# Will this change to a Trainium2 kernel pass its check?

The kernel runs 3 model parts in a row (jina, sd15, granite350) on the 8 cores of one Trainium2 chip. It is written with Tile and Bass and kept as a source tree under src/, which a build step joins into one file. The check builds it, runs it in the instruction-level simulator with the race detector on, and compares the outputs with a reference. The source before the change passes.

## The change

~~~diff
--- a/src/common/consts.py
+++ b/src/common/consts.py
@@ -25,11 +25,12 @@
     ])
 def make(k):
     c = k.const
-    with Section(k, "consts", c.eye_f, c.eye, c.ones, *c.eps.values()) as s:
+    with Section(k, "consts", c.eye_f, c.eye, *c.eps.values()) as s:
+        d = s.dve(k.dve.memset(c.ones[:], 1.0))
+        s.out(s.DVE, d, c.ones)
         for t in c.raw:
             d = s.dve(k.dve.memset(t[:], 0.0))
             s.out(s.DVE, d, t)
-        s.dve(k.dve.memset(c.ones[:], 1.0))
         for e, t in c.eps.items():
             s.dve(k.dve.memset(t[:], e))
         s.dve(k.dve.tensor_copy(out=c.eye[:], in_=c.eye_f[:]))
--- a/src/common/stream.py
+++ b/src/common/stream.py
@@ -3,10 +3,12 @@
         self.k = k
         self.rings = {"sp": [k.tc.alloc_semaphore(f"load_sp{i}") for i in range(10)], "act": [k.tc.alloc_semaphore(f"load_act{i}") for i in range(6)]}
         self.turn = {"sp": 0, "act": 0}
-    def load(self, name, loads, queue="sp"):
+    def load(self, name, loads, queue="sp", after=None):
         ring, done, total, own = self.rings[queue], {}, {}, {}
         engine = {"sp": self.k.sp, "act": self.k.act}[queue]
         with self.k.tc.tile_critical(name=name, done=done):
+            if after is not None:
+                engine.keepalive_nop([engine.lower_ap(after[:])])
             for tensor, dst, src in loads:
                 if tensor.name not in own:
                     own[tensor.name] = ring[self.turn[queue] % len(ring)], tensor
@@ -18,6 +20,8 @@
                 engine.dma_start(out=dst, in_=src).then_inc(sem, 16)
                 total[sem] = total.get(sem, 0) + 16
             last = {}
+            if after is not None:
+                last[own[loads[0][0].name][0]] = [after]
             for sem, tensor in own.values():
                 last.setdefault(sem, []).append(tensor)
             for sem, tensors in last.items():
--- /dev/null
+++ b/src/common/warm.py
@@ -0,0 +1,8 @@
+from src.common.section import Section
+def warm(k, bank, n):
+    ones = k.const.ones
+    with Section(k, "warm", ones, bank) as s:
+        for _ in range(n):
+            last = k.pe.matmul(bank[:, 0:512], lhsT=ones[:], rhs=ones[:].unsqueeze(1).to_broadcast([128, 4, 128]), start=True, stop=True)
+        s.pe(last)
+
--- a/src/granite/attend.py
+++ b/src/granite/attend.py
@@ -42,10 +42,14 @@
         p = s.act(k.act.activation(out=t.p_new[:], in_=new, func=ACT.Exp, scale=SCALE))
         k.pe.wait_ge(s.ACT, a)
         n = s.pe(mm.acc(k, sums, ((c.ones[:, 0:64], t.pt[:, parity].rearrange("p b h -> p (b h)")) for parity in range(2))))
-        for i in range(PAIRS):
-            b, h = divmod(i, KV)
-            at = HEADS * b + 4 * h
-            last = mm.acc(k, mix[:, at : at + 4], ((t.values[i // 16][:, i % 16, 64 * x : 64 * x + 64], t.pt[:, x, b, 4 * h : 4 * h + 4]) for x in range(2)))
+        for x in range(2):
+            for i in range(PAIRS):
+                b, h = divmod(i, KV)
+                at = HEADS * b + 4 * h
+                last = k.pe.matmul(
+                    mix[:, at : at + 4], lhsT=t.values[i // 16][:, i % 16, 64 * x : 64 * x + 64], rhs=t.pt[:, x, b, 4 * h : 4 * h + 4],
+                    start=x == 0 and i == 0, stop=x == 1, skip_group_check=True,
+                )
         _normalize(k, s, n, p, s.pe(last), mix, sums)
 def _maxima(k, s, at, turned, rows):
     t = k.granite
--- a/src/granite/load.py
+++ b/src/granite/load.py
@@ -6,14 +6,12 @@
     return [(part, part[:], src[:, STEP * i : STEP * i + STEP, :]) for i, part in enumerate(parts)]
 def _weight(k, w, name):
     return w, w[:], k.ins[f"granite350_w_{name}"][:, :].rearrange(TILED, p=128)
-def past_keys(k):
-    k.stream.load("g_load_keys", _past(k, "k", k.granite.past))
-def projections(k):
+def past_keys(k, after):
+    k.stream.load("g_load_keys", _past(k, "k", k.granite.past), after=after)
+def past_values(k, after):
+    k.stream.load("g_load_values", _past(k, "v", k.granite.values), after=after)
+def weights(k, names, after):
     t = k.granite
-    k.stream.load("g_load_qkv", [_weight(k, w, x) for w, x in ((t.wq, "q"), (t.wk, "k"), (t.wv, "v"), (t.wo, "o"))])
-def past_values(k):
-    k.stream.load("g_load_values", _past(k, "v", k.granite.values))
-def feed(k):
-    t = k.granite
-    k.stream.load("g_load_feed", [_weight(k, w, x) for w, x in ((t.w_gate, "gate"), (t.w_up, "up"), (t.w_down, "down"))])
+    tensors = {"q": t.wq, "k": t.wk, "v": t.wv, "o": t.wo, "gate": t.w_gate, "up": t.w_up, "down": t.w_down}
+    k.stream.load("g_load_w", [_weight(k, tensors[x], x) for x in names], after=after)
 
--- a/src/jina/attend.py
+++ b/src/jina/attend.py
@@ -21,11 +21,11 @@
     slots = p.part.slots
     return [SimpleNamespace(p=p, i=i, slot=slot, c=c, b=(first + 3 * i + c) % 2) for i, slot in enumerate(slots) for c in range(3)]
 def scores(k, u, bank):
-    t, b, eye = k.jina, u.b, k.const.eye
+    t, b = k.jina, u.b
     rows = slice(64, 128) if u.c == 1 else slice(0, 64)
     q, key = (t.q_c, t.k_c) if u.c == 2 else (t.q_ab, t.k_ab)
     both = lambda ap: ap.rearrange("p (a j) -> p a j", a=2)
-    with Section(k, "j_scores", q, key, t.bias[u.c], t.s[b], t.low[b], t.sum[b], t.inv[b], eye) as s:
+    with Section(k, "j_scores", q, key, t.bias[u.c], t.s[b], t.low[b]) as s:
         for lo, hi in ((0, 512), (512, 768)):
             last = k.pe.matmul(bank[:, lo:hi], lhsT=q[rows, 128 * u.slot : 128 * u.slot + 128], rhs=key[rows, lo:hi], start=True, stop=True)
         n = s.pe(last)
@@ -37,16 +37,15 @@
         s.out(s.DVE, d, bank)
         k.act.wait_ge(s.DVE, d)
         a = s.act(k.act.activation(out=t.p[b][:], in_=t.s[b][:], func=ACT.Exp, bias=t.low[b][:], scale=-1.0, accum_out=t.sum[b][:]))
-        s.out(s.ACT, a, t.p[b])
-        k.dve.wait_ge(s.ACT, a)
+        s.out(s.ACT, a, t.p[b], t.sum[b])
+def turn(k, u):
+    t, b, b4, b5 = k.jina, u.b, k.ps.b4, k.ps.b5
+    with Section(k, "j_turn", t.pt[b], t.sum[b], t.inv[b], k.const.eye) as s:
+        at = lambda j: slice(128 * j, 128 * j + 128)
         d = s.dve(k.dve.reciprocal(out=t.inv[b][:], in_=t.sum[b][:]))
         k.dve.wait_ge(s.DVE, d)
-        d = s.dve(k.dve.tensor_scalar(out=t.diag[b][:], in0=eye[:], scalar1=t.inv[b][:], scalar2=None, op0=ALU.mult))
-        s.out(s.DVE, d, t.diag[b])
-def turn(k, u):
-    t, b, b4, b5 = k.jina, u.b, k.ps.b4, k.ps.b5
-    with Section(k, "j_turn", t.pt[b]) as s:
-        at = lambda j: slice(128 * j, 128 * j + 128)
+        d = s.dve(k.dve.tensor_scalar(out=t.diag[b][:], in0=k.const.eye[:], scalar1=t.inv[b][:], scalar2=None, op0=ALU.mult))
+        k.pe.wait_ge(s.DVE, d)
         for j in range(4):
             last = mm.turn(k, b4[:, at(j)], t.p[b][:, at(j)], t.diag[b][:])
         n = s.pe(last)
--- a/src/jina/plan.py
+++ b/src/jina/plan.py
@@ -14,6 +14,7 @@
         _feed(p, r)
     t.xo = r.place("j_xo", [96, D])
     t.xo_t = r.place("j_xo_t", [128, TILES, 96], F32)
+    t.y_s = r.place("s_y", [32, 640])
     return t
 def _attention(t, r):
     t.x = [r.place(f"j_x{i}", [128, D]) for i in range(6)]
--- a/src/jina/qkv.py
+++ b/src/jina/qkv.py
@@ -2,13 +2,14 @@
 from src.common import mm, vectors
 from src.common.section import Section
 ACT, ALU = mybir.ActivationFunctionType, mybir.AluOpType
+def turn(k):
+    t = k.jina
+    with Section(k, "j_turn_x", *t.x, t.x_t, k.const.eye, k.ps.P0, k.ps.P1) as s:
+        _turn(k, s)
 def project(k):
-    t, ps, eye = k.jina, k.ps, k.const.eye
-    used = (*t.x, t.x_t, t.wq, t.wk, t.wv, t.k_ab, t.k_c, t.q_ab, t.q_c, t.v, eye, k.const.vec[0], ps.P0, ps.P1, ps.b4, ps.b5, ps.b6, ps.b7)
+    t, ps = k.jina, k.ps
+    used = (t.x_t, t.wq, t.wk, t.wv, t.k_ab, t.k_c, t.q_ab, t.q_c, t.v, k.const.vec[0], ps.P0, ps.P1, ps.b4, ps.b5, ps.b6, ps.b7)
     with Section(k, "j_qkv", *used) as s:
-        free = _turn(k, s)
-        for sem, at in free[-2:]:
-            k.pe.wait_ge(sem, at)
         _project(k, s)
 def _turn(k, s):
     t, free = k.jina, []
@@ -26,7 +27,6 @@
         else:
             k.dve.wait_ge(s.PE, n)
             free.append((s.DVE, s.dve(k.dve.tensor_copy(out=dst, in_=src))))
-    return free
 def _features(k, ps, w, lo, hi, n):
     t = k.jina
     for a in range(0, n, 512):
--- a/src/schedule.py
+++ b/src/schedule.py
@@ -1,5 +1,6 @@
 from src.common import consts, exchange, ffn, norm, rows_out, vectors
 from src.common.ctx import Ctx
+from src.common.warm import warm
 from src.granite import attend as g_attend
 from src.granite import config as granite
 from src.granite import feed as g_feed
@@ -44,16 +45,18 @@
     consts.load_own(k)
     vectors.load(k, name(jina.VECTORS)[:3], "act")
     ffn.table(k, ffn.LOGS)
+    warm(k, k.ps.b7, 10)
     vectors.load(k, name(jina.VECTORS)[3:], "sp")
     k.dve.memset(k.jina.wo_c[64:128], 0.0)
     j_load.own(k)
     s_load.memory(k)
     vectors.load(k, name(sd15.VECTORS + granite.VECTORS), "sp")
-    s_load.weights(k)
+    s_load.attention(k)
     g_keys.shift_table(k)
     j_attend.bias_tiles(k)
     for p in (k.jina.crit, k.jina.rest):
         k.dve.memset(p.mix[:], 0.0)
+    j_qkv.turn(k)
     vectors.make(k, 0, k.ps.b7)
     j_qkv.project(k)
 def _jina(k):
@@ -62,41 +65,40 @@
     a, b, c = j_attend.scores, j_attend.turn, j_attend.mix
     u = j_attend.units(crit, 0) + j_attend.units(rest, 3)
     a(k, u[0], ps.P0), a(k, u[1], ps.P1), b(k, u[0]), a(k, u[2], ps.P0), c(k, u[0])
-    b(k, u[1]), a(k, u[3], ps.P1), c(k, u[1]), b(k, u[2]), c(k, u[2])
+    b(k, u[1]), c(k, u[1]), b(k, u[2]), c(k, u[2])
     exchange.scatter(k, crit.mix_in[:], crit.mix[:])
     j_mixer.own_rows(k)
-    b(k, u[3]), a(k, u[4], ps.P0), c(k, u[3])
+    a(k, u[3], ps.P0), b(k, u[3]), a(k, u[4], ps.P0), c(k, u[3])
+    s_load.feed(k, crit.mix_in)
     j_mixer.project(k, crit)
-    b(k, u[4]), a(k, u[5], ps.P0)
     norm.layer(k, j_mixer.job(k, crit, "a"))
     exchange.gather(k, crit.all[:], crit.x1_b[:].rearrange(FLAT))
     ffn.table(k, ffn.TANH)
     j_mixer.add_bias(k, crit)
-    c(k, u[4]), b(k, u[5]), a(k, u[6], ps.P0), c(k, u[5]), b(k, u[6]), a(k, u[7], ps.P0), c(k, u[6])
+    b(k, u[4]), a(k, u[5], ps.P0), c(k, u[4]), b(k, u[5]), a(k, u[6], ps.P0), c(k, u[5])
     banks = (ps.P1[:, 0:512], 0), (ps.P1[:, 512:1024], 1), (ps.b6[:], 2)
     ffn.whole(k, j_mixer.net(k, crit), (ps.P1, ps.b6), banks)
     ffn.table(k, ffn.LOGS)
     exchange.scatter(k, crit.sums[:], crit.all[:])
-    b(k, u[7]), a(k, u[8], ps.P0), c(k, u[7]), b(k, u[8]), c(k, u[8])
-    g_load.past_keys(k)
-    g_load.projections(k)
+    b(k, u[6]), a(k, u[7], ps.P0), c(k, u[6]), b(k, u[7]), a(k, u[8], ps.P0), c(k, u[7])
+    vectors.make(k, 1, ps.b4)
     j_mixer.total(k, crit)
     norm.layer(k, j_mixer.job(k, crit, "m"))
 def _sd15(k):
     t, ps, rest = k.sd15, k.ps, k.jina.rest
     every, sums = t.all[:, :, 0:160], t.sums[:, :, 0:160]
+    b, c, u = j_attend.turn, j_attend.mix, j_attend.units(rest, 3)
     net = j_mixer.net(k, rest)
-    vectors.make(k, 1, ps.b4)
-    g_keys.rotation(k)
     norm.layer(k, s_own.first_job(k, k.jina.crit.y_t))
     exchange.gather(k, every, t.h[:].rearrange(FLAT))
+    b(k, u[5]), c(k, u[5])
     exchange.scatter(k, rest.mix_in[:], rest.mix[:])
     s_own.residual(k, k.jina.crit.y_t)
     s_memory.make(k)
-    rows_out.turn(k, k.jina.crit.y_t, k.jina.crit.y, 6, 32, ps.P0)
+    g_keys.rotation(k)
     s_own.scores(k)
+    g_load.past_keys(k, t.qk)
     j_mixer.project(k, rest)
-    g_load.feed(k)
     s_own.values(k)
     exchange.scatter(k, sums, every)
     norm.layer(k, j_mixer.job(k, rest, "a"))
@@ -104,47 +106,59 @@
     exchange.gather(k, t.cross[:], t.pack[:])
     s_cross.total(k)
     norm.layer(k, s_cross.job(k, "c"))
+    ffn.table(k, ffn.TANH)
     s_cross.add_bias(k, "sd15_b_co")
-    g_keys.turn(k, 0)
-    s_cross.attend(k)
+    s_cross.scores(k)
+    g_load.weights(k, "qkv", t.cross_q)
+    ffn.part_gate(k, net, 0)
+    s_cross.values(k)
+    ffn.table(k, ffn.LOGS)
     s_cross.project(k)
+    ffn.part_up(k, net, 0)
     norm.layer(k, s_cross.job(k, "m"))
     exchange.gather(k, every, t.h[:].rearrange(FLAT))
     ffn.table(k, ffn.TANH)
     s_cross.add_bias(k, "sd15_b_down")
     j_mixer.add_bias(k, rest)
-    g_load.past_values(k)
-    ffn.part_gate(k, net, 0), ffn.part_up(k, net, 0)
+    g_keys.turn(k, 0), g_keys.turn(k, 1), g_keys.turn(k, 2), g_keys.turn(k, 3)
+    g_load.weights(k, "o", t.all)
     ffn.whole(k, s_feed.net(k), (ps.P1, ps.b6, ps.b7), ((ps.b7[:], 0), (ps.P1[:, 0:512], 0), (ps.P1[:, 512:1024], 1)))
     exchange.scatter(k, sums, every)
-    ffn.part_gate(k, net, 1), ffn.part_up(k, net, 1), ffn.part_gate(k, net, 2), ffn.part_up(k, net, 2)
+    ffn.part_gate(k, net, 1), ffn.part_up(k, net, 1)
     ffn.table(k, ffn.LOGS)
+    g_load.past_values(k, t.sums)
     s_feed.total(k)
 def _granite(k):
     t, ps, rest, crit = k.granite, k.ps, k.jina.rest, k.jina.crit
     every, sums = t.all[:, :, 0:128], t.sums[:, :, 0:128]
     net = j_mixer.net(k, rest)
-    for i in range(1, 8):
-        g_keys.turn(k, i)
     g_project.start(k, k.sd15.y_t)
     norm.rms(k, g_project.job(k, "a"))
+    g_keys.turn(k, 4), g_keys.turn(k, 5)
+    g_project.project(k)
+    ffn.table(k, ffn.TANH)
+    ffn.part_gate(k, net, 2), ffn.part_up(k, net, 2)
+    g_keys.turn(k, 6), g_keys.turn(k, 7)
+    g_load.weights(k, ("gate", "up", "down"), t.prod)
     for m in range(6):
         ffn.part_down(k, net, m)
     exchange.scatter(k, rest.sums[:], rest.all[:])
+    g_attend.attend(k)
+    ffn.table(k, ffn.LOGS)
+    rows_out.turn(k, crit.y_t, crit.y, 6, 32, ps.P0)
     rows_out.send(k, "j_crit", crit.y, 32, 768, k.outs[0][0:256, :])
     rows_out.turn(k, k.sd15.y_t, k.sd15.y, 5, 32, ps.P0)
-    g_project.project(k)
-    rows_out.send(k, "s", k.sd15.y, 32, 640, k.outs[1][:, :])
-    g_attend.attend(k)
-    j_mixer.total(k, rest)
-    norm.layer(k, j_mixer.job(k, rest, "m"))
     g_feed.out_project(k)
     norm.rms(k, g_project.job(k, "m"))
     exchange.gather(k, every, t.h[:].rearrange(FLAT))
     ffn.table(k, ffn.TANH)
-    rows_out.turn(k, rest.y_t, rest.y, 6, 64, ps.P0)
+    j_mixer.total(k, rest)
     ffn.whole(k, g_feed.net(k), (ps.P1, ps.b6, ps.b7), ((ps.b6[:], 0), (ps.b7[:], 0)))
     exchange.scatter(k, sums, every)
+    ffn.table(k, ffn.LOGS)
+    norm.layer(k, j_mixer.job(k, rest, "m"))
+    rows_out.turn(k, rest.y_t, rest.y, 6, 64, ps.P0)
+    rows_out.send(k, "s", k.sd15.y, 32, 640, k.outs[1][:, :])
     rows_out.send(k, "j_rest", rest.y, 64, 768, k.outs[0][256:768, :])
     g_feed.total(k)
     rows_out.turn(k, t.y_t, t.y, 8, 16, ps.P0)
--- a/src/sd15/cross.py
+++ b/src/sd15/cross.py
@@ -27,25 +27,29 @@
     t, bank = k.sd15, k.ps.P1
     with Section(k, "s_total_own", t.sums, t.x, k.const.eye, bank) as s:
         _added(k, s, bank[:, 0:FLAT], s.pe(ffn.total(k, t.sums[:, :, 0:FLAT], bank[:, 0:FLAT])))
-def attend(k):
+def _head(ap, h):
+    return ap[:, ROWS * h : ROWS * h + ROWS]
+def scores(k):
     t, ps = k.sd15, k.ps
     one, two = ps.P1[:, 0:512], ps.P1[:, 512:1024]
-    used = (t.h, t.wcq, t.cross, t.cross_q, t.cross_mix, t.p, t.pt, *t.diag, t.low, t.neg, t.sum, t.inv, k.const.eye, ps.P1, ps.b6)
-    with Section(k, "s_cross", *used) as s:
-        head = lambda ap, h: ap[:, ROWS * h : ROWS * h + ROWS]
+    with Section(k, "s_cross", t.h, t.wcq, t.cross, t.cross_q, t.low, t.neg, t.sum, t.inv, k.const.eye, ps.P1) as s:
         for h in range(HEADS):
-            last = mm.acc(k, head(one[0:WIDTH], h), ((t.wcq[:, f, WIDTH * h : WIDTH * h + WIDTH], t.h[:, f, :]) for f in range(TILES)))
+            last = mm.acc(k, _head(one[0:WIDTH], h), ((t.wcq[:, f, WIDTH * h : WIDTH * h + WIDTH], t.h[:, f, :]) for f in range(TILES)))
         n = s.pe(last)
         k.act.wait_ge(s.PE, n)
         a = s.act(k.act.copy(out=t.cross_q[:], in_=one[0:WIDTH, 0 : HEADS * ROWS]))
         k.pe.wait_ge(s.ACT, a)
         for h in range(HEADS):
             g, j = divmod(h, 4)
-            last = k.pe.matmul(two[32 * j : 32 * j + 32, MEM * g : MEM * g + MEM], lhsT=head(t.cross_q, h), rhs=t.cross[0:WIDTH, h, 0:MEM], start=True, stop=True, tile_position=(0, 32 * j))
+            last = k.pe.matmul(two[32 * j : 32 * j + 32, MEM * g : MEM * g + MEM], lhsT=_head(t.cross_q, h), rhs=t.cross[0:WIDTH, h, 0:MEM], start=True, stop=True, tile_position=(0, 32 * j))
         n = s.pe(last)
         a, d = softmax.rows(k, s, two[:, 0 : 2 * MEM].rearrange("p (g n) -> p g n", g=2), t.p[:, :, 0:MEM], t, 2, SCALE, n)
-        k.pe.wait_ge(s.ACT, a)
-        k.pe.wait_ge(s.DVE, d)
+        s.out(s.ACT, a, t.p)
+        s.out(s.DVE, d, *t.diag)
+def values(k):
+    t, ps = k.sd15, k.ps
+    mix = ps.P1[0:WIDTH, 0 : HEADS * ROWS]
+    with Section(k, "s_cross_values", t.cross, t.cross_mix, t.p, t.pt, *t.diag, ps.P1, ps.b6) as s:
         for g in range(2):
             last = mm.turn(k, ps.b6[:, 128 * g : 128 * g + 128], t.p[:, g, 0:MEM], t.diag[g][:])
         n = s.pe(last)
@@ -53,10 +57,10 @@
         a = s.act(k.act.copy(out=t.pt[:, 0], in_=ps.b6[:, 0:256]))
         k.pe.wait_ge(s.ACT, a)
         for h in range(HEADS):
-            last = k.pe.matmul(head(one[0:WIDTH], h), lhsT=t.cross[:, h, MEM : MEM + WIDTH], rhs=t.pt[:, 0, 32 * h : 32 * h + 32], start=True, stop=True)
+            last = k.pe.matmul(_head(mix, h), lhsT=t.cross[:, h, MEM : MEM + WIDTH], rhs=t.pt[:, 0, 32 * h : 32 * h + 32], start=True, stop=True)
         n = s.pe(last)
         k.act.wait_ge(s.PE, n)
-        s.act(k.act.copy(out=t.cross_mix[:], in_=one[0:WIDTH, 0 : HEADS * ROWS]))
+        s.act(k.act.copy(out=t.cross_mix[:], in_=mix))
 def project(k):
     t, bank = k.sd15, k.ps.P1
     with Section(k, "s_project", t.wco, t.cross_mix, t.x, bank) as s:
--- a/src/sd15/load.py
+++ b/src/sd15/load.py
@@ -4,14 +4,18 @@
     loads = [(t.mem, t.mem[:], ins["sd15_mem"][:, :])]
     loads += [(w, w[:], ins[f"sd15_w_{x}"][:, :].rearrange(TILED, p=128)) for w, x in ((t.wck, "ck"), (t.wcv, "cv"))]
     k.stream.load("s_load_memory", loads)
-def weights(k):
+def _weight(k, w, x):
+    return w, w[:], k.ins[f"sd15_w_{x}"][:, :].rearrange(TILED, p=128)
+def attention(k):
     t, ins = k.sd15, k.ins
-    weight = lambda w, x: (w, w[:], ins[f"sd15_w_{x}"][:, :].rearrange(TILED, p=128))
-    down = ins["sd15_w_down"]
     k.stream.load("s_load", [
-        weight(t.wq, "q"), weight(t.wk, "k"), weight(t.wv, "v"), (t.wo, t.wo[:], ins["sd15_w_o"][:, :]),
-        weight(t.wcq, "cq"), (t.wco, t.wco[:], ins["sd15_w_co"][:, :].rearrange("(h e) c -> e h c", h=8)),
-        weight(t.w_gate, "gate"), weight(t.w_up, "up"),
+        _weight(k, t.wq, "q"), _weight(k, t.wk, "k"), _weight(k, t.wv, "v"), (t.wo, t.wo[:], ins["sd15_w_o"][:, :]),
+        _weight(k, t.wcq, "cq"), (t.wco, t.wco[:], ins["sd15_w_co"][:, :].rearrange("(h e) c -> e h c", h=8)),
+    ])
+def feed(k, after):
+    t, down = k.sd15, k.ins["sd15_w_down"]
+    k.stream.load("s_load_feed", [
+        _weight(k, t.w_gate, "gate"), _weight(k, t.w_up, "up"),
         (t.w_down, t.w_down[:, 0:2, :], down[0:256, :].rearrange(TILED, p=128)), (t.w_down, t.w_down[0:64, 2, :], down[256:320, :]),
-    ])
+    ], after=after)
 
--- a/src/sd15/plan.py
+++ b/src/sd15/plan.py
@@ -2,7 +2,7 @@
 from src.common.arena import F32
 from src.sd15.config import D, HEADS, KEYS, MEM, ROWS, TILES, WIDTH
 def place(arena, jina):
-    t = SimpleNamespace(all=jina.crit.all, sums=jina.crit.sums, big=jina.crit.big, hid=jina.crit.hid, y=jina.crit.y)
+    t = SimpleNamespace(all=jina.crit.all, sums=jina.crit.sums, big=jina.crit.big, hid=jina.crit.hid, y=jina.y_s)
     w = arena.region("sd15_weights")
     t.wcq, t.wco = w.place("s_wcq", [128, TILES, D]), w.place("s_wco", [WIDTH, HEADS, D])
     t.wq, t.wk, t.wv = (w.place(f"s_w{x}", [128, TILES, WIDTH]) for x in "qkv")
~~~

## Review

Memory placement decides which tiles share bytes, and the change adds a tile named s_y in the jina plan. How does src/common/arena.py place tiles and regions?

~~~text
$ cat -n src/common/arena.py | sed -n '1,50p'
1	from types import SimpleNamespace
2	from concourse import mybir
3	F32, BF16 = mybir.dt.float32, mybir.dt.bfloat16
4	SIZE = 207 * 1024
5	BANK = 512
6	KB = 1024
7	MAP = {
8	    "const": (0, 6),
9	    "jina_weights": (6, 27),
10	    "granite_feed": (6, 12),
11	    "jina_rows": (33, 60),
12	    "jina_attn": (93, 66),
13	    "granite_past": (93, 16),
14	    "granite_wq": (109, 16),
15	    "granite_wo": (125, 16),
16	    "granite_wkv": (141, 8),
17	    "sd15_rows": (149, 10),
18	    "sd15_weights": (159, 30),
19	    "granite_values": (159, 16),
20	    "granite_rows": (176, 13),
21	    "granite_rotation": (205, 2),
22	    "granite_keys": (189, 16),
23	    "sd15_memory": (189, 6),
24	}
25	class Region:
26	    def __init__(self, arena, start, size):
27	        self.arena, self.start, self.size, self.used = arena, start, size, 0
28	    def place(self, name, shape, dtype=BF16):
29	        nbytes = 4 if dtype == F32 else 2
30	        for n in shape[1:]:
31	            nbytes *= n
32	        at = self.used
33	        self.used = -(-(at + nbytes) // 32) * 32
34	        assert self.used <= self.size, f"{name}: {self.used} bytes, the region has {self.size}"
35	        return self.arena.nc.alloc_sbuf_tensor_at(name, list(shape), dtype, offset=self.arena.base + self.start + at)
36	class Arena:
37	    def __init__(self, nc):
38	        self.nc = nc
39	        self.base = -(-nc.sbuf_base // 32) * 32
40	        nc.alloc_sbuf_tensor("arena", [128, SIZE], mybir.dt.uint8)
41	        self.ps = SimpleNamespace()
42	        for i in range(2):
43	            setattr(self.ps, f"P{i}", nc.alloc_psum_tensor(f"P{i}", [128, 2 * BANK], F32))
44	        for i in range(4, 8):
45	            setattr(self.ps, f"b{i}", nc.alloc_psum_tensor(f"b{i}", [128, BANK], F32))
46	        self.consts = self.region("const")
47	    def region(self, name, skip=0):
48	        start, size = (int(n * KB) for n in MAP[name])
49	        assert start + size <= SIZE, name
50	        return Region(self, start + skip, size - skip)
~~~

The arena regions overlap: jina_attn 93 to 159 kB covers sd15_rows at 149 and granite_past at 93. How do the jina tiles lie in jina_rows and jina_attn, where s_y is added?

~~~text
$ cat -n src/jina/plan.py | sed -n '1,50p'
1	from types import SimpleNamespace
2	from src.common.arena import F32
3	from src.jina.config import CRIT, D, HIDDEN, REST, TILES
4	def place(arena):
5	    t = SimpleNamespace(crit=SimpleNamespace(part=CRIT), rest=SimpleNamespace(part=REST))
6	    _attention(t, arena.region("jina_attn"))
7	    w = arena.region("jina_weights")
8	    t.wo_ab, t.wo_c = (w.place(f"j_wo_{x}", [128, 4, D]) for x in ("ab", "c"))
9	    t.w_gate, t.w_up = (w.place(f"j_w_{x}", [128, TILES, HIDDEN]) for x in ("gate", "up"))
10	    t.w_down = w.place("j_w_down", [128, HIDDEN // 128, D])
11	    r = arena.region("jina_rows")
12	    for p in (t.crit, t.rest):
13	        _rows(p, r)
14	        _feed(p, r)
15	    t.xo = r.place("j_xo", [96, D])
16	    t.xo_t = r.place("j_xo_t", [128, TILES, 96], F32)
17	    return t
18	def _attention(t, r):
19	    t.x = [r.place(f"j_x{i}", [128, D]) for i in range(6)]
20	    t.x_t = r.place("j_x_t", [128, TILES, D])
21	    t.wq, t.wk, t.wv = (r.place(f"j_w{x}", [128, TILES, 192]) for x in "qkv")
22	    t.gap = r.place("j_gap", [128, 2, 640], F32)
23	    t.slope = r.place("j_slope", [128, 3], F32)
24	    t.slope_b = r.place("j_slope_b", [128, 3])
25	    t.bias = [r.place(f"j_bias{c}", [128, 2, 640], F32) for c in range(3)]
26	    t.k_ab, t.k_c = r.place("j_k_ab", [128, D]), r.place("j_k_c", [64, D])
27	    t.q_ab, t.q_c = r.place("j_q_ab", [128, 384]), r.place("j_q_c", [64, 384])
28	    t.v = r.place("j_v", [128, 6, 192])
29	    t.s = [r.place(f"j_s{i}", [128, D], F32) for i in range(2)]
30	    t.p = [r.place(f"j_p{i}", [128, D]) for i in range(2)]
31	    t.pt = [r.place(f"j_pt{i}", [128, D]) for i in range(2)]
32	    t.diag = [r.place(f"j_diag{i}", [128, 128]) for i in range(2)]
33	    t.low, t.sum, t.inv = ([r.place(f"j_{x}{i}", [128, 1], F32) for i in range(2)] for x in ("low", "sum", "inv"))
34	def _rows(p, r):
35	    n, rows = p.part.name, p.part.rows
36	    p.mix = r.place(f"j_mix_{n}", [128, 8, rows])
37	    p.mix_in = r.place(f"j_mix_in_{n}", [128, 8, rows])
38	    p.x1 = r.place(f"j_x1_{n}", [128, TILES, rows], F32)
39	    p.x1_b = r.place(f"j_x1_b_{n}", [128, TILES, rows])
40	    p.all = r.place(f"j_all_{n}", [128, 8, TILES * rows])
41	    p.sums = r.place(f"j_sums_{n}", [128, 8, TILES * rows])
42	    p.y_t = r.place(f"j_y_t_{n}", [128, TILES, rows])
43	    p.y = r.place(f"j_y_{n}", [rows, D])
44	    p.z, p.c, p.w = (r.place(f"j_{x}_{n}", [128, TILES, rows], F32) for x in "zcw")
45	    p.z_b, p.q = (r.place(f"j_{x}_{n}", [128, TILES, rows]) for x in ("z_b", "q"))
46	    p.r = r.place(f"j_r_{n}", [128, 2, rows], F32)
47	def _feed(p, r):
48	    n, rows = p.part.name, p.part.count
49	    p.big = [[r.place(f"j_f{i}{j}_{n}", [128, rows], F32) for i in range(3)] for j in range(2 if rows == 256 else 1)]
50	    p.hid = [r.place(f"j_hid{m}_{n}", [128, rows]) for m in range(3)]
~~~

The sd15 tiles in sd15_rows, sd15_weights and sd15_memory share bytes with jina and granite tiles by the map. Which tiles are they, at which sizes, and in which regions?

~~~text
$ cat -n src/sd15/plan.py | sed -n '1,30p'
1	from types import SimpleNamespace
2	from src.common.arena import F32
3	from src.sd15.config import D, HEADS, KEYS, MEM, ROWS, TILES, WIDTH
4	def place(arena, jina):
5	    t = SimpleNamespace(all=jina.crit.all, sums=jina.crit.sums, big=jina.crit.big, hid=jina.crit.hid, y=jina.crit.y)
6	    w = arena.region("sd15_weights")
7	    t.wcq, t.wco = w.place("s_wcq", [128, TILES, D]), w.place("s_wco", [WIDTH, HEADS, D])
8	    t.wq, t.wk, t.wv = (w.place(f"s_w{x}", [128, TILES, WIDTH]) for x in "qkv")
9	    t.wo = w.place("s_wo", [WIDTH, D])
10	    t.w_gate, t.w_up = (w.place(f"s_w_{x}", [128, TILES, 320]) for x in ("gate", "up"))
11	    t.w_down = w.place("s_w_down", [128, 3, D])
12	    m = arena.region("sd15_memory")
13	    t.mem, t.mem_t = m.place("s_mem", [128, 768]), m.place("s_mem_t", [128, 6, 128])
14	    t.wck, t.wcv = (m.place(f"s_wc{x}", [128, 6, WIDTH]) for x in "kv")
15	    t.pack = m.place("s_pack", [128, MEM + WIDTH])
16	    t.cross = arena.consts.place("s_cross", [128, 8, MEM + WIDTH])
17	    _rows(t, arena.region("sd15_rows"))
18	    return t
19	def _rows(t, r):
20	    t.x = r.place("s_x", [128, TILES, ROWS], F32)
21	    t.c, t.w = (r.place(f"s_{x}", [128, TILES, ROWS], F32) for x in "cw")
22	    t.h, t.q, t.z_b, t.y_t = (r.place(f"s_{x}", [128, TILES, ROWS]) for x in ("h", "q", "z_b", "y_t"))
23	    t.r = r.place("s_r", [128, 2, ROWS], F32)
24	    t.qk, t.v_t = r.place("s_qk", [WIDTH, 2 * KEYS]), r.place("s_v_t", [WIDTH, KEYS])
25	    t.v = r.place("s_v", [128, 2, WIDTH])
26	    t.p, t.pt = r.place("s_p", [128, 2, KEYS]), r.place("s_pt", [128, 2, KEYS])
27	    t.diag = [r.place(f"s_diag{i}", [128, 128]) for i in range(2)]
28	    t.low, t.neg, t.sum, t.inv = (r.place(f"s_{x}", [128, 2], F32) for x in ("low", "neg", "sum", "inv"))
29	    t.mix = r.place("s_mix", [WIDTH, KEYS])
30	    t.cross_q, t.cross_mix = (r.place(f"s_cross_{x}", [WIDTH, HEADS * ROWS]) for x in ("q", "mix"))
~~~

Which documentation lines describe done, tile_critical bodies and keepalive_nop?

~~~text
$ grep -rnE 'tile_critical|keepalive_nop|manual_schedule' docs
(library or docs, not printed)
~~~

The grep pointed to docs/trainium-docs/programming-models/02-tile.md at 118 to 176 for critical sections, done and keepalive_nop. What rules hold for done entries and tiles that the section uses?

~~~text
$ cat -n docs/trainium-docs/programming-models/02-tile.md | sed -n '112,190p'
(library or docs, not printed)
~~~

The docs lines show that, with done=, Tile holds an instruction inside a body until previous work on the tensors it accesses is over; that tensors which alloc_sbuf_tensor_at placed on shared bytes under different names are aliases, unless the kernel built the handle itself, and that Tile keeps their accesses in order at the edges of a body and in code that is in no body, even where the bytes touched differ; and that the kernel has to list true values. In src/jina/attend.py, where are t.diag, t.p, t.pt, t.v, b4 and b5 listed, and at which counts?

~~~text
$ cat -n src/jina/attend.py | sed -n '1,79p'
1	from types import SimpleNamespace
2	from concourse import mybir
3	from src.common import mm, vectors
4	from src.common.section import Section
5	ACT, ALU = mybir.ActivationFunctionType, mybir.AluOpType
6	def bias_tiles(k):
7	    t, sign = k.jina, k.const.sign
8	    with Section(k, "j_bias", t.gap, t.slope, t.slope_b, *t.bias, sign) as s:
9	        n = s.pool(k.pool.iota(t.gap[:], [[0, 2], [2, 640]], base=-512, channel_multiplier=-2, allow_small_or_imprecise_dtypes=True))
10	        k.act.wait_ge(s.POOL, n)
11	        s.act(k.act.activation(out=t.gap[:, 0, :], in_=t.gap[:, 0, :], func=ACT.Abs))
12	        a = s.act(k.act.activation(out=t.gap[:, 1, :], in_=t.gap[:, 1, :], func=ACT.Abs, bias=sign[:]))
13	        d = s.dve(k.dve.tensor_scalar(out=t.slope[:], in0=t.slope_b[:], scalar1=-1.0, scalar2=None, op0=ALU.mult))
14	        k.pool.wait_ge(s.ACT, a)
15	        k.pool.wait_ge(s.DVE, d)
16	        for c in range(3):
17	            s.pool(k.pool.tensor_scalar(out=t.bias[c][:], in0=t.gap[:], scalar1=t.slope[:, c : c + 1], scalar2=None, op0=ALU.mult))
18	def window(slot):
19	    return slice(256 - 128 * slot, 640 - 128 * slot)
20	def units(p, first):
21	    slots = p.part.slots
22	    return [SimpleNamespace(p=p, i=i, slot=slot, c=c, b=(first + 3 * i + c) % 2) for i, slot in enumerate(slots) for c in range(3)]
23	def scores(k, u, bank):
24	    t, b, eye = k.jina, u.b, k.const.eye
25	    rows = slice(64, 128) if u.c == 1 else slice(0, 64)
26	    q, key = (t.q_c, t.k_c) if u.c == 2 else (t.q_ab, t.k_ab)
27	    both = lambda ap: ap.rearrange("p (a j) -> p a j", a=2)
28	    with Section(k, "j_scores", q, key, t.bias[u.c], t.s[b], t.low[b], t.sum[b], t.inv[b], eye) as s:
29	        for lo, hi in ((0, 512), (512, 768)):
30	            last = k.pe.matmul(bank[:, lo:hi], lhsT=q[rows, 128 * u.slot : 128 * u.slot + 128], rhs=key[rows, lo:hi], start=True, stop=True)
31	        n = s.pe(last)
32	        k.dve.wait_ge(s.PE, n)
33	        d = s.dve(k.dve.tensor_tensor_reduce(
34	            out=both(t.s[b][:]), in0=both(bank[:, 0:768]), in1=t.bias[u.c][:, :, window(u.slot)],
35	            scale=-1.0, scalar=3.0e38, op0=ALU.add, op1=ALU.min, accum_out=t.low[b][:],
36	        ))
37	        s.out(s.DVE, d, bank)
38	        k.act.wait_ge(s.DVE, d)
39	        a = s.act(k.act.activation(out=t.p[b][:], in_=t.s[b][:], func=ACT.Exp, bias=t.low[b][:], scale=-1.0, accum_out=t.sum[b][:]))
40	        s.out(s.ACT, a, t.p[b])
41	        k.dve.wait_ge(s.ACT, a)
42	        d = s.dve(k.dve.reciprocal(out=t.inv[b][:], in_=t.sum[b][:]))
43	        k.dve.wait_ge(s.DVE, d)
44	        d = s.dve(k.dve.tensor_scalar(out=t.diag[b][:], in0=eye[:], scalar1=t.inv[b][:], scalar2=None, op0=ALU.mult))
45	        s.out(s.DVE, d, t.diag[b])
46	def turn(k, u):
47	    t, b, b4, b5 = k.jina, u.b, k.ps.b4, k.ps.b5
48	    with Section(k, "j_turn", t.pt[b]) as s:
49	        at = lambda j: slice(128 * j, 128 * j + 128)
50	        for j in range(4):
51	            last = mm.turn(k, b4[:, at(j)], t.p[b][:, at(j)], t.diag[b][:])
52	        n = s.pe(last)
53	        k.act.wait_ge(s.PE, n)
54	        a = s.act(k.act.copy(out=t.pt[b][:, 0:512], in_=b4[:]))
55	        for j in range(2):
56	            last = mm.turn(k, b5[:, at(j)], t.p[b][:, at(4 + j)], t.diag[b][:])
57	        n = s.pe(last)
58	        s.out(s.PE, n, t.p[b], t.diag[b])
59	        k.dve.wait_ge(s.PE, n)
60	        d = s.dve(k.dve.tensor_copy(out=t.pt[b][:, 512:768], in_=b5[:, 0:256]))
61	        s.out(s.ACT, a, b4)
62	        s.out(s.DVE, d, b5)
63	def mix(k, u):
64	    t, b, p, bank = k.jina, u.b, u.p, k.ps.b7
65	    with Section(k, "j_mix", t.v, *([k.const.vec[0], p.mix] if u.c == 2 else [])) as s:
66	        rows = slice(64, 128) if u.c == 1 else slice(0, 64)
67	        out = bank[0:64, 128:256] if u.c == 2 else bank[rows, 0:128]
68	        n = s.pe(mm.acc(k, out, ((t.v[:, j, 64 * u.c : 64 * u.c + 64], t.pt[b][:, 128 * j : 128 * j + 128]) for j in range(6))))
69	        s.out(s.PE, n, t.pt[b])
70	        if u.c < 2:
71	            return s.out(s.PE, n, bank)
72	        half = p.part.half
73	        blocks = 128 // half
74	        dst = p.mix[:, blocks * u.i : blocks * (u.i + 1), :]
75	        view = lambda rows, at: bank[0:rows, at : at + 128].rearrange("p (s i) -> p s i", i=half)
76	        k.act.wait_ge(s.PE, n)
77	        s.act(k.act.activation(out=dst[:, :, 0:half], in_=view(128, 0), func=ACT.Identity, bias=vectors.column(k, "jina_b_v", 0, 128)))
78	        a = s.act(k.act.activation(out=dst[0:64, :, half : 2 * half], in_=view(64, 128), func=ACT.Identity, bias=vectors.column(k, "jina_b_v", 1, 64)))
79	        s.out(s.ACT, a, bank)
~~~

The jina lines list t.p, t.sum and t.diag truly. The hazards are u[8]'s p in jina_attn against sd15_rows at 149 kB, and s_y's room. Which sd15 tiles does first_job in src/sd15/own.py write?

~~~text
$ cat -n src/sd15/own.py | sed -n '1,77p'
1	from types import SimpleNamespace
2	from concourse import mybir
3	from src.common import mm, softmax, vectors
4	from src.common.section import Section
5	from src.sd15.config import D, EPS, KEYS, ROWS, SCALE, TILES, WIDTH
6	ALU = mybir.AluOpType
7	def first_job(k, y0):
8	    t = k.sd15
9	    rows = y0[:, 0:TILES, :]
10	    return SimpleNamespace(
11	        z=rows, z_b=rows, src=(y0,), bank=k.ps.b6, t=t, tiles=TILES, n=ROWS, dim=D, gain="sd15_g_a", bias="sd15_b_a", eps=EPS,
12	        outs=[(t.h[:], t.h)],
13	    )
14	def residual(k, y0):
15	    t = k.sd15
16	    with Section(k, "s_residual", y0, t.x, k.const.vec[1]) as s:
17	        s.dve(k.dve.tensor_tensor(out=t.x[:], in0=y0[:, 0:TILES, :], in1=vectors.columns(k, "sd15_b_o", TILES, ROWS), op=ALU.add))
18	def _every(k):
19	    return k.sd15.all[:, :, 0 : TILES * ROWS].rearrange("p r (m i) -> p m r i", m=TILES)
20	def scores(k):
21	    t, ps, every = k.sd15, k.ps, _every(k)
22	    used = (t.all, t.wq, t.wk, t.wv, t.qk, t.v_t, t.low, t.neg, t.sum, t.inv, k.const.eye, ps.P1, ps.b6)
23	    one, two = ps.P1[:, 0:512], ps.P1[:, 512:1024]
24	    with Section(k, "s_scores", *used) as s:
25	        for i, w in enumerate((t.wq, t.wk)):
26	            last = mm.acc(k, one[0:WIDTH, KEYS * i : KEYS * i + KEYS], ((w[:, f, :], every[:, f]) for f in range(TILES)))
27	        n = s.pe(last)
28	        k.act.wait_ge(s.PE, n)
29	        a = s.act(k.act.copy(out=t.qk[:], in_=one[0:WIDTH]))
30	        n = s.pe(mm.acc(k, two[0:WIDTH, 0:KEYS], ((t.wv[:, f, :], every[:, f]) for f in range(TILES))))
31	        k.dve.wait_ge(s.PE, n)
32	        s.dve(k.dve.tensor_copy(out=t.v_t[:], in_=two[0:WIDTH, 0:KEYS]))
33	        k.pe.wait_ge(s.ACT, a)
34	        for i in range(2):
35	            last = k.pe.matmul(ps.b6[:, KEYS * i : KEYS * i + KEYS], lhsT=t.qk[:, 128 * i : 128 * i + 128], rhs=t.qk[:, KEYS : 2 * KEYS], start=True, stop=True)
36	        n = s.pe(last)
37	        a, d = softmax.rows(k, s, ps.b6[:].rearrange("p (g n) -> p g n", g=2), t.p[:], t, 2, SCALE, n)
38	        s.out(s.ACT, a, t.p)
39	        s.out(s.DVE, d, *t.diag)
40	def values(k):
41	    t, ps, every = k.sd15, k.ps, _every(k)
42	    used = (t.all, t.wo, t.v_t, t.v, t.p, t.pt, *t.diag, t.mix, k.const.eye, ps.P1, ps.b6, ps.b7)
43	    one, two = ps.P1[:, 0:512], ps.P1[:, 512:1024]
44	    with Section(k, "s_values", *used) as s:
45	        for i in range(2):
46	            last = mm.turn(k, ps.b7[:, WIDTH * i : WIDTH * i + WIDTH], t.v_t[:, 128 * i : 128 * i + 128], k.const.eye[0:WIDTH, 0:WIDTH])
47	        n = s.pe(last)
48	        k.act.wait_ge(s.PE, n)
49	        s.act(k.act.copy(out=t.v[:].rearrange("p i e -> p (i e)"), in_=ps.b7[:, 0 : 2 * WIDTH]))
50	        for i, bank in enumerate((one, two)):
51	            for g in range(2):
52	                last = mm.turn(k, bank[:, 128 * g : 128 * g + 128], t.p[:, g, 128 * i : 128 * i + 128], t.diag[g][:])
53	            n = s.pe(last)
54	            if i == 0:
55	                k.act.wait_ge(s.PE, n)
56	                a = s.act(k.act.copy(out=t.pt[:, 0], in_=one[:, 0:KEYS]))
57	            else:
58	                k.dve.wait_ge(s.PE, n)
59	                d = s.dve(k.dve.tensor_copy(out=t.pt[:, 1], in_=two[:, 0:KEYS]))
60	        k.pe.wait_ge(s.ACT, a)
61	        k.pe.wait_ge(s.DVE, d)
62	        mix = ps.b7[0:WIDTH, 0:KEYS]
63	        n = s.pe(mm.acc(k, mix, ((t.v[:, i, :], t.pt[:, i]) for i in range(2))))
64	        k.act.wait_ge(s.PE, n)
65	        a = s.act(k.act.copy(out=t.mix[:], in_=mix))
66	        k.pe.wait_ge(s.ACT, a)
67	        for bank, tiles in ((one, (0, 1)), (two, (2, 3)), (ps.b6[:], (4,))):
68	            for j, m in enumerate(tiles):
69	                last = k.pe.matmul(bank[:, KEYS * j : KEYS * j + KEYS], lhsT=t.wo[:, 128 * m : 128 * m + 128], rhs=t.mix[:], start=True, stop=True)
70	            n = s.pe(last)
71	            dst, src = every[:, tiles[0] : tiles[-1] + 1], bank[:, 0 : KEYS * len(tiles)].rearrange("p (m r i) -> p m r i", m=len(tiles), r=8)
72	            if tiles[0] == 2:
73	                k.dve.wait_ge(s.PE, n)
74	                s.dve(k.dve.tensor_copy(out=dst, in_=src))
75	            else:
76	                k.act.wait_ge(s.PE, n)
77	                s.act(k.act.copy(out=dst, in_=src))
~~~

The offset of j_p0 depends on the sizes in the jina configuration. What are D, TILES, rows, counts and slots there?

~~~text
$ cat -n src/jina/config.py | sed -n '1,22p'
1	HEADS4, ALL = ("core_a", "core_b"), ("core_a", "core_b", "hbm")
2	D, TILES, HIDDEN, HEAD = 768, 6, 384, 64
3	EPS = 1e-05
4	SHARDS = {
5	    **{f"jina_w_{x}": (None, HEADS4) for x in "qkv"},
6	    **{f"jina_b_{x}": (HEADS4,) for x in "qkv"},
7	    "jina_slope": (HEADS4,),
8	    **{f"jina_w_{x}": (None, ALL) for x in ("gate", "up")},
9	    **{f"jina_b_{x}": (ALL,) for x in ("gate", "up")},
10	    "jina_w_down": (ALL, None),
11	}
12	VECTORS = [
13	    *((f"jina_b_{x}", (128, 64)) for x in "qkv"),
14	    *((f"jina_{x}", (128,) * 6) for x in ("b_o", "g_a", "b_a", "b_down", "g_m", "b_m")),
15	    *((f"jina_b_{x}", (128,) * 3) for x in ("gate", "up")),
16	]
17	class Part:
18	    def __init__(self, name, first, count, slots):
19	        self.name, self.first, self.count, self.slots = name, first, count, slots
20	        self.rows, self.half = count // 8, count // 16
21	CRIT = Part("crit", 0, 256, (0,))
22	REST = Part("rest", 256, 512, (1, 2))
~~~

The offsets of the sd15 row tiles depend on the sd15 sizes. What are D, ROWS, TILES, KEYS, MEM and WIDTH in src/sd15/config.py?

~~~text
$ cat -n src/sd15/config.py | sed -n '1,12p'
1	ALL = ("core_a", "core_b", "hbm")
2	D, TILES, HEADS, WIDTH, ROWS, KEYS, MEM = 640, 5, 8, 80, 32, 256, 128
3	EPS, SCALE = 1e-05, 0.111803399
4	SHARDS = {
5	    **{f"sd15_w_{x}": (None, ALL) for x in ("q", "k", "v", "ck", "cv", "gate", "up")},
6	    **{f"sd15_w_{x}": (ALL, None) for x in ("o", "down")},
7	    **{f"sd15_b_{x}": (ALL,) for x in ("gate", "up")},
8	}
9	VECTORS = [
10	    *((f"sd15_{x}", (128,) * 5) for x in ("g_a", "b_a", "b_o", "g_c", "b_c", "b_co", "g_m", "b_m", "b_down")),
11	    *((f"sd15_b_{x}", (128, 128, 64)) for x in ("gate", "up")),
12	]
~~~

The job passed to norm.layer names the tiles. Which of the job's tiles does src/common/norm.py write, and on which engines and in which order?

~~~text
$ cat -n src/common/norm.py | sed -n '1,51p'
1	from concourse import mybir
2	from src.common import mm, vectors
3	from src.common.section import Section
4	ACT, ALU = mybir.ActivationFunctionType, mybir.AluOpType
5	def _sums(k, ps, x, tiles):
6	    return mm.acc(k, ps, ((k.const.ones[:], x[:, m, :]) for m in range(tiles)))
7	def _wide(ap, j):
8	    return ap.unsqueeze(1).to_broadcast([128, j.tiles, j.n])
9	def center(k, j):
10	    t, mean = j.t, j.bank[:, 0 : j.n]
11	    with Section(k, "center", *j.src, t.c, t.w, t.q, j.bank, k.const.ones, vectors.tile_of(k, j.gain)) as s:
12	        p = s.pe(_sums(k, mean, j.z_b, j.tiles))
13	        k.dve.wait_ge(s.PE, p)
14	        d = s.dve(k.dve.scalar_tensor_tensor(out=t.c[:], in0=_wide(mean, j), scalar=-1.0 / j.dim, in1=j.z, op0=ALU.mult, op1=ALU.add))
15	        k.act.wait_ge(s.DVE, d)
16	        s.act(k.act.activation(out=t.q[:], in_=t.c[:], func=ACT.Square))
17	        k.dve.wait_ge(s.DVE, d)
18	        s.dve(k.dve.tensor_tensor(out=t.w[:], in0=t.c[:], in1=vectors.columns(k, j.gain, j.tiles, j.n), op=ALU.mult))
19	def _inverse(k, s, j, at=None):
20	    t, var = j.t, j.bank[:, 0 : j.n]
21	    if at:
22	        k.pe.wait_ge(s.ACT, at)
23	    p = s.pe(_sums(k, var, t.q, j.tiles))
24	    k.act.wait_ge(s.PE, p)
25	    a = s.act(k.act.activation(out=t.r[:, 0], in_=var, func=ACT.Ln, bias=k.const.eps[j.eps][:], scale=1.0 / j.dim))
26	    k.act.wait_ge(s.ACT, a)
27	    return s.act(k.act.activation(out=t.r[:, 1], in_=t.r[:, 0], func=ACT.Exp, scale=-0.5))
28	def finish(k, j):
29	    t = j.t
30	    with Section(k, "finish", t.w, t.q, t.r, t.c, j.bank, k.const.ones, k.const.eps[j.eps], vectors.tile_of(k, j.bias)) as s:
31	        a = _inverse(k, s, j)
32	        k.dve.wait_ge(s.ACT, a)
33	        d = s.dve(k.dve.tensor_tensor(out=t.c[:], in0=t.w[:], in1=_wide(t.r[:, 1], j), op=ALU.mult))
34	        k.dve.wait_ge(s.DVE, d)
35	        for out, tensor in j.outs:
36	            d = s.dve(k.dve.tensor_tensor(out=out, in0=t.c[:], in1=vectors.columns(k, j.bias, j.tiles, j.n), op=ALU.add))
37	            s.out(s.DVE, d, tensor)
38	def layer(k, j):
39	    center(k, j)
40	    finish(k, j)
41	def rms(k, j):
42	    t = j.t
43	    with Section(k, "rms", *j.src, t.w, t.q, t.r, j.bank, k.const.ones, k.const.eps[j.eps], vectors.tile_of(k, j.gain)) as s:
44	        a = s.act(k.act.activation(out=t.q[:], in_=j.z, func=ACT.Square))
45	        d = s.dve(k.dve.tensor_tensor(out=t.w[:], in0=j.z, in1=vectors.columns(k, j.gain, j.tiles, j.n), op=ALU.mult))
46	        a = _inverse(k, s, j, a)
47	        k.dve.wait_ge(s.ACT, a)
48	        k.dve.wait_ge(s.DVE, d)
49	        (out, tensor), = j.outs
50	        d = s.dve(k.dve.tensor_tensor(out=out, in0=t.w[:], in1=_wide(t.r[:, 1], j), op=ALU.mult))
51	        s.out(s.DVE, d, tensor)
~~~

With TILES 5 and ROWS 32, s_w, s_h and s_q at 149 kB plus 1280, 1920 and 2240 fall on j_p0, at 93 kB plus 58944 to 60480, and norm.py writes all three. Another hazard is b7: u[6] and u[7] leave halves there that u[8] completes, and j_mixer.total with its norm now stands between. Which banks and tiles do total, project and job in src/jina/mixer.py use?

~~~text
$ cat -n src/jina/mixer.py | sed -n '1,55p'
1	from types import SimpleNamespace
2	from concourse import mybir
3	from src.common import ffn, mm, vectors
4	from src.common.section import Section
5	from src.jina.config import D, EPS, TILES
6	ACT, ALU = mybir.ActivationFunctionType, mybir.AluOpType
7	def banks(k, p):
8	    return (k.ps.P1, k.ps.b6) if p.part.first == 0 else (k.ps.P0, k.ps.b5)
9	def own_rows(k):
10	    t, bank, eye = k.jina, k.ps.P1, k.const.eye
11	    with Section(k, "j_own", t.xo, t.xo_t, bank, eye, k.const.vec[0]) as s:
12	        for m in range(TILES):
13	            last = mm.turn(k, bank[:, 128 * m : 128 * m + 96], t.xo[:, 128 * m : 128 * m + 128], eye[0:96, 0:96])
14	        n = s.pe(last)
15	        k.dve.wait_ge(s.PE, n)
16	        view = bank[:, 0:768].rearrange("p (m r) -> p m r", m=TILES)[:, :, 0:96]
17	        s.dve(k.dve.tensor_tensor(out=t.xo_t[:], in0=view, in1=vectors.columns(k, "jina_b_o", TILES, 96), op=ALU.add))
18	def _added(k, s, p, n, base):
19	    rows = p.part.rows
20	    view = banks(k, p)[0][:, 0 : TILES * rows].rearrange("p (m r) -> p m r", m=TILES)
21	    k.dve.wait_ge(s.PE, n)
22	    for out in (p.z_b, p.z):
23	        d = s.dve(k.dve.tensor_tensor(out=out[:], in0=view, in1=base, op=ALU.add))
24	        s.out(s.DVE, d, out)
25	def project(k, p):
26	    t, rows, half = k.jina, p.part.rows, p.part.half
27	    wide, _ = banks(k, p)
28	    first = 0 if p.part.first == 0 else 32
29	    with Section(k, "j_project", t.wo_ab, t.wo_c, t.xo_t, p.mix_in, wide) as s:
30	        for m in range(TILES):
31	            cols = slice(128 * m, 128 * m + 128)
32	            ab = ((t.wo_ab[:, g, cols], p.mix_in[:, 2 * g : 2 * g + 2, 0:half]) for g in range(4))
33	            c = ((t.wo_c[:, g, cols], p.mix_in[:, 2 * g : 2 * g + 2, half : 2 * half]) for g in range(4))
34	            last = mm.acc(k, wide[:, rows * m : rows * m + rows], (*ab, *c))
35	        _added(k, s, p, s.pe(last), t.xo_t[:, :, first : first + rows])
36	def job(k, p, x):
37	    outs = [(p.x1_b[:], p.x1_b), (p.x1[:], p.x1)] if x == "a" else [(p.y_t[:], p.y_t)]
38	    return SimpleNamespace(
39	        z=p.z[:], z_b=p.z_b[:], src=(p.z, p.z_b), bank=banks(k, p)[1], t=p, tiles=TILES, n=p.part.rows, dim=D,
40	        gain=f"jina_g_{x}", bias=f"jina_b_{x}", eps=EPS, outs=outs,
41	    )
42	def add_bias(k, p):
43	    with Section(k, "j_bias_down", p.x1, k.const.vec[0]) as s:
44	        s.dve(k.dve.tensor_tensor(out=p.x1[:], in0=p.x1[:], in1=vectors.columns(k, "jina_b_down", TILES, p.part.rows), op=ALU.add))
45	def total(k, p):
46	    wide, _ = banks(k, p)
47	    with Section(k, "j_total", p.sums, p.x1, wide, k.const.eye) as s:
48	        _added(k, s, p, s.pe(ffn.total(k, p.sums, wide[:, 0 : TILES * p.part.rows])), p.x1[:])
49	def net(k, p):
50	    t = k.jina
51	    x = p.all[:].rearrange("p r (m i) -> p m r i", m=TILES)
52	    return SimpleNamespace(
53	        name="jina", act="gelu", tiles=TILES, widths=(128, 128, 128), n=8 * p.part.rows, x=lambda f: x[:, f], every=p.all,
54	        gate=t.w_gate, up=t.w_up, down=t.w_down, tmp=p.big, hid=p.hid, out=x,
55	    )
~~~

mixer.py shows total and job on P1 and b6 for crit, so b7 keeps u[6] and u[7] halves there. For the bytes of j_p0, does lib/concourse hold a race or read check, in a Rust stub, that compares the tensor of a read with that of the last write?

~~~text
$ grep -rnE '(class|def) .*([Rr]ace_?[Dd]et|[Uu]ninit|[Pp]oison|[Nn]on_?[Ff]inite|[Bb]ad_?[Rr]ead|[Ss]tale|[Cc]lobbered)|reads? .*(bytes|memory) .*(written|another|different)' lib/concourse
(library or docs, not printed)
~~~

The grep answered yes: bass_interp_rust.pyi 461 to 465 describes a test of whether the bytes a read meets had their last write by way of the same tensor. The lines that the grep matched do not show whether it is on by default. With the p0 overwrite in the changed order of src/schedule.py, does the check end in a bad read?

## Verdict

1. The change moves turn and mix of u[8] from _jina into _sd15, behind norm.layer(first_job) and the gather; scores of u[8] stay in _jina.
2. REST.slots is (1, 2), so u[8] has b = (3 + 3 + 2) % 2 = 0 and its probabilities lie in j_p0.
3. Placement: j_p0 starts in jina_attn at 58944 bytes (45888 through j_bias2, 3072 for k, 1536 for q, 2304 for v, 6144 for s) and ends at 60480. sd15_rows starts at (149 - 93) * 1024 = 57344 there. s_w covers 58624 to 59264, s_h 59264 to 59584, s_q 59584 to 59904: j_p0 is hit.
4. norm.py lines 14 to 18 and 33 to 36 write t.w, t.q and t.h. Before, turn of u[8] had read j_p0 first. Now it reads afterwards. j_p0 and these tiles are placed by alloc_sbuf_tensor_at under different names, so Tile orders their accesses at the edges of the sections and a race is unlikely, but the bytes belong to sd15.
5. Closed: s_y (59904 + 1280 = 61184 of 61440 bytes); listed counts of t.p, t.sum and t.diag; b7 between u[7] and u[8].
6. Open: the warm matmul's broadcast, later granite order, the gated loads across cores. If the read test is off, NaN is likely, as float32 halves are read as bfloat16. Step 4 weighs most: bad read.

Forecast: bad read.

## The check

~~~text
tile_stack_jina_sd15_granite350.py: 35 modules, 1406 lines
E   concourse.bass_interp.WorkerFailure: Worker process crashed during simulation: 1 (exit code 1), 2 (exit code 1), 3 (exit code 1), 4 (exit code 1), 5 (exit code 1), 6 (exit code 1), 7 (exit code 1), 8 (exit code 1)
E   Worker 1 raised RuntimeError: Attempt to read data for sbuf tensor timed_kernel/j_p0_127 (id: 40) accessed memory that's potentially conflicting with
E     - timed_kernel/s_w_207 (debug: Some(OpDebugInfo(OpDebugInfoData { op_name: None, tensorizer_id: None, filename: Some("tile_stack_jina_sd15_granite350.py"), lineno: Some(38), bass_funcname: Some("common_arena__Region.place"), kernel_name: Some("test_tile_stack_jina_sd15_granite350:timed_kernel"), 
E    [len(self.mem_ids) = 182]
E   caused by RuntimeError: in instruction I-1267: OpDebugInfo(OpDebugInfoData { op_name: None, tensorizer_id: None, filename: Some("tile_stack_jina_sd15_granite350.py"), lineno: Some(188), bass_funcname: Some("common_mm__turn"), kernel_name: Some("test_tile_stack_jina_sd15_granite350:timed_kernel"), 
E   (The other workers' errors are in this exception's `raised`, and on stderr.)
1 failed
~~~

## Finding the cause

The message answers that the read test is on: mm.turn read j_p0 where s_w had been written. One cure keeps the new order: place tiles dead by then at the tail of jina_attn. Which lines of src/jina use the six x tiles?

~~~text
$ grep -rnE '\.x\b|j_x|\bt\.x_t' src/jina
src/jina/plan.py:15:    t.xo = r.place("j_xo", [96, D])
src/jina/plan.py:16:    t.xo_t = r.place("j_xo_t", [128, TILES, 96], F32)
src/jina/plan.py:20:    t.x = [r.place(f"j_x{i}", [128, D]) for i in range(6)]
src/jina/plan.py:21:    t.x_t = r.place("j_x_t", [128, TILES, D])
src/jina/plan.py:39:    p.x1 = r.place(f"j_x1_{n}", [128, TILES, rows], F32)
src/jina/plan.py:40:    p.x1_b = r.place(f"j_x1_b_{n}", [128, TILES, rows])
src/jina/load.py:10:    k.stream.load("j_load_x", [(t.x[i], t.x[i][:], (mine if i < 3 else other)[i % 3]) for i in range(6)])
src/jina/qkv.py:7:    with Section(k, "j_turn_x", *t.x, t.x_t, k.const.eye, k.ps.P0, k.ps.P1) as s:
src/jina/qkv.py:11:    used = (t.x_t, t.wq, t.wk, t.wv, t.k_ab, t.k_c, t.q_ab, t.q_c, t.v, k.const.vec[0], ps.P0, ps.P1, ps.b4, ps.b5, ps.b6, ps.b7)
src/jina/qkv.py:21:            last = mm.turn(k, bank[:, 128 * f : 128 * f + 128], t.x[i][:, 128 * f : 128 * f + 128], k.const.eye[:])
src/jina/qkv.py:23:        dst, src = t.x_t[:, :, 128 * i : 128 * i + 128], bank[:, 0:768].rearrange("p (f r) -> p f r", f=6)
src/jina/qkv.py:34:        last = mm.acc(k, ps[0 : hi - lo, a:b], ((w[:, f, lo:hi], t.x_t[:, f, a:b]) for f in range(6)))
src/jina/qkv.py:56:            last = mm.acc(k, bank[:, 192 * j : 192 * j + 192], ((t.x_t[:, f, block], t.wv[:, f, :]) for f in range(6)))
~~~

The x tiles could also feed a DMA or a later step. What does src/jina/load.py load into tiles of jina_attn?

~~~text
$ cat -n src/jina/load.py | sed -n '1,23p'
1	from concourse import bass
2	TILED = "(t p) c -> p t c"
3	def weights(k):
4	    t, ins = k.jina, k.ins
5	    k.stream.load("j_load_w", [(w, w[:], ins[f"jina_w_{x}"][:, :].rearrange(TILED, p=128)) for w, x in ((t.wk, "k"), (t.wv, "v"), (t.wq, "q"))], "act")
6	def positions(k):
7	    t = k.jina
8	    x = k.ins["jina_x"][:, :].rearrange("(s p two) f -> two s p f", two=2, p=128)
9	    mine, other = (x[bass.ds(at, 1)][0] for at in (k.parity, k.sp.snap(1 - k.parity)))
10	    k.stream.load("j_load_x", [(t.x[i], t.x[i][:], (mine if i < 3 else other)[i % 3]) for i in range(6)])
11	def own(k):
12	    t, ins = k.jina, k.ins
13	    loads, at = [], 0
14	    for p in (t.crit.part, t.rest.part):
15	        rows = ins["jina_x"][p.first : p.first + p.count, :].rearrange("(r i two) f -> r two i f", r=8, two=2)
16	        for parity in range(2):
17	            loads.append((t.xo, t.xo[at : at + p.half, :], rows[bass.ds(k.pid, 1), parity][0]))
18	            at += p.half
19	    wo = ins["jina_w_o"][:, :].rearrange("(g r) f -> r g f", r=192)
20	    loads += [(t.wo_ab, t.wo_ab[:], wo[0:128]), (t.wo_c, t.wo_c[0:64], wo[128:192])]
21	    for w, x in ((t.w_gate, "gate"), (t.w_up, "up"), (t.w_down, "down")):
22	        loads.append((w, w[:], ins[f"jina_w_{x}"][:, :].rearrange(TILED, p=128)))
23	    k.stream.load("j_load_own", loads)
~~~

The placement has to hold for the steps that now stand between scores and turn of u[8]. What do lines 58 to 130 of the changed src/schedule.py show as to order and calls?

~~~text
$ cat -n src/schedule.py | sed -n '58,130p'
58	        k.dve.memset(p.mix[:], 0.0)
59	    j_qkv.turn(k)
60	    vectors.make(k, 0, k.ps.b7)
61	    j_qkv.project(k)
62	def _jina(k):
63	    t, ps = k.jina, k.ps
64	    crit, rest = t.crit, t.rest
65	    a, b, c = j_attend.scores, j_attend.turn, j_attend.mix
66	    u = j_attend.units(crit, 0) + j_attend.units(rest, 3)
67	    a(k, u[0], ps.P0), a(k, u[1], ps.P1), b(k, u[0]), a(k, u[2], ps.P0), c(k, u[0])
68	    b(k, u[1]), c(k, u[1]), b(k, u[2]), c(k, u[2])
69	    exchange.scatter(k, crit.mix_in[:], crit.mix[:])
70	    j_mixer.own_rows(k)
71	    a(k, u[3], ps.P0), b(k, u[3]), a(k, u[4], ps.P0), c(k, u[3])
72	    s_load.feed(k, crit.mix_in)
73	    j_mixer.project(k, crit)
74	    norm.layer(k, j_mixer.job(k, crit, "a"))
75	    exchange.gather(k, crit.all[:], crit.x1_b[:].rearrange(FLAT))
76	    ffn.table(k, ffn.TANH)
77	    j_mixer.add_bias(k, crit)
78	    b(k, u[4]), a(k, u[5], ps.P0), c(k, u[4]), b(k, u[5]), a(k, u[6], ps.P0), c(k, u[5])
79	    banks = (ps.P1[:, 0:512], 0), (ps.P1[:, 512:1024], 1), (ps.b6[:], 2)
80	    ffn.whole(k, j_mixer.net(k, crit), (ps.P1, ps.b6), banks)
81	    ffn.table(k, ffn.LOGS)
82	    exchange.scatter(k, crit.sums[:], crit.all[:])
83	    b(k, u[6]), a(k, u[7], ps.P0), c(k, u[6]), b(k, u[7]), a(k, u[8], ps.P0), c(k, u[7])
84	    vectors.make(k, 1, ps.b4)
85	    j_mixer.total(k, crit)
86	    norm.layer(k, j_mixer.job(k, crit, "m"))
87	def _sd15(k):
88	    t, ps, rest = k.sd15, k.ps, k.jina.rest
89	    every, sums = t.all[:, :, 0:160], t.sums[:, :, 0:160]
90	    b, c, u = j_attend.turn, j_attend.mix, j_attend.units(rest, 3)
91	    net = j_mixer.net(k, rest)
92	    norm.layer(k, s_own.first_job(k, k.jina.crit.y_t))
93	    exchange.gather(k, every, t.h[:].rearrange(FLAT))
94	    b(k, u[5]), c(k, u[5])
95	    exchange.scatter(k, rest.mix_in[:], rest.mix[:])
96	    s_own.residual(k, k.jina.crit.y_t)
97	    s_memory.make(k)
98	    g_keys.rotation(k)
99	    s_own.scores(k)
100	    g_load.past_keys(k, t.qk)
101	    j_mixer.project(k, rest)
102	    s_own.values(k)
103	    exchange.scatter(k, sums, every)
104	    norm.layer(k, j_mixer.job(k, rest, "a"))
105	    exchange.gather(k, rest.all[:], rest.x1_b[:].rearrange(FLAT))
106	    exchange.gather(k, t.cross[:], t.pack[:])
107	    s_cross.total(k)
108	    norm.layer(k, s_cross.job(k, "c"))
109	    ffn.table(k, ffn.TANH)
110	    s_cross.add_bias(k, "sd15_b_co")
111	    s_cross.scores(k)
112	    g_load.weights(k, "qkv", t.cross_q)
113	    ffn.part_gate(k, net, 0)
114	    s_cross.values(k)
115	    ffn.table(k, ffn.LOGS)
116	    s_cross.project(k)
117	    ffn.part_up(k, net, 0)
118	    norm.layer(k, s_cross.job(k, "m"))
119	    exchange.gather(k, every, t.h[:].rearrange(FLAT))
120	    ffn.table(k, ffn.TANH)
121	    s_cross.add_bias(k, "sd15_b_down")
122	    j_mixer.add_bias(k, rest)
123	    g_keys.turn(k, 0), g_keys.turn(k, 1), g_keys.turn(k, 2), g_keys.turn(k, 3)
124	    g_load.weights(k, "o", t.all)
125	    ffn.whole(k, s_feed.net(k), (ps.P1, ps.b6, ps.b7), ((ps.b7[:], 0), (ps.P1[:, 0:512], 0), (ps.P1[:, 512:1024], 1)))
126	    exchange.scatter(k, sums, every)
127	    ffn.part_gate(k, net, 1), ffn.part_up(k, net, 1)
128	    ffn.table(k, ffn.LOGS)
129	    g_load.past_values(k, t.sums)
130	    s_feed.total(k)
~~~

The order around u[8] in the changed schedule matters for what else reaches the tail of jina_attn. Which other lines of src place memory by region or with a skip?

~~~text
$ grep -rnE '\.region\(|skip|alloc_sbuf' src
src/common/arena.py:35:        return self.arena.nc.alloc_sbuf_tensor_at(name, list(shape), dtype, offset=self.arena.base + self.start + at)
src/common/arena.py:40:        nc.alloc_sbuf_tensor("arena", [128, SIZE], mybir.dt.uint8)
src/common/arena.py:46:        self.consts = self.region("const")
src/common/arena.py:47:    def region(self, name, skip=0):
src/common/arena.py:50:        return Region(self, start + skip, size - skip)
src/common/ffn.py:74:            start=unit == 0 and i == 0, stop=unit == len(net.widths) - 1, skip_group_check=True,
src/jina/plan.py:6:    _attention(t, arena.region("jina_attn"))
src/jina/plan.py:7:    w = arena.region("jina_weights")
src/jina/plan.py:11:    r = arena.region("jina_rows")
src/sd15/plan.py:6:    w = arena.region("sd15_weights")
src/sd15/plan.py:12:    m = arena.region("sd15_memory")
src/sd15/plan.py:17:    _rows(t, arena.region("sd15_rows"))
src/granite/plan.py:6:    t.wq = arena.region("granite_wq").place("g_wq", [128, TILES, D])
src/granite/plan.py:7:    w = arena.region("granite_wkv")
src/granite/plan.py:9:    f = arena.region("granite_feed")
src/granite/plan.py:12:    past, keys, values = (arena.region(f"granite_{x}") for x in ("past", "keys", "values"))
src/granite/plan.py:17:    t.wo = arena.region("granite_wo").place("g_wo", [128, TILES, D])
src/granite/plan.py:18:    r = arena.region("granite_rotation")
src/granite/plan.py:21:    _rows(t, arena.region("granite_rows"))
src/granite/attend.py:17:            last = k.pe.matmul(out[:, :, b, heads], lhsT=t.keys[i // 16][:, i % 16, :], rhs=t.q2[:, :, b, heads], start=i == 0, stop=False, skip_group_check=True)
src/granite/attend.py:23:        k.pe.matmul(new, lhsT=c.ones[0:64, 0:64], rhs=t.prod[:], start=True, stop=False, skip_group_check=True)
src/granite/attend.py:34:                last = k.pe.matmul(scores[:, at : at + 128], lhsT=c.ones[:], rhs=t.diag[g][:], start=False, stop=True, skip_group_check=True)
src/granite/attend.py:37:            last = k.pe.matmul(new[:, 128 * g : 128 * g + 128], lhsT=c.ones[:, 0:64], rhs=t.diag[g][:], start=False, stop=True, skip_group_check=True)
src/granite/attend.py:51:                    start=x == 0 and i == 0, stop=x == 1, skip_group_check=True,
~~~

The lines show the x tiles loaded in load.py line 10 and read in qkv.py line 21, within j_turn_x, and the grep in src/jina shows no later reader. Does placing them last in jina_attn, under sd15_rows, keep j_p0 intact and let the kernel pass?

The message names a read of j_p0 by mm.turn that met s_w. Line 94 of the changed src/schedule.py now runs turn for rest unit u[5], the u[8] of _jina, after norm.layer(first_job) on line 92; its scores stay on line 83. The unit has b = 0, so its probabilities lie in j_p0, bytes 58944 to 60480 of jina_attn. sd15_rows begins at (149 - 93) * 1024 = 57344 there, and s_w, s_h and s_q cover 58624 to 59904. center in norm.py writes s_w before turn reads j_p0. So the order as written itself loses the data. The x tiles, 6 * 1536 = 9216 bytes, have their last read in j_turn_x and, placed last, can lie under sd15_rows instead, all but their first 768 bytes.

~~~diff
--- a/src/jina/plan.py
+++ b/src/jina/plan.py
@@ -17,7 +17,6 @@
     t.y_s = r.place("s_y", [32, 640])
     return t
 def _attention(t, r):
-    t.x = [r.place(f"j_x{i}", [128, D]) for i in range(6)]
     t.x_t = r.place("j_x_t", [128, TILES, D])
     t.wq, t.wk, t.wv = (r.place(f"j_w{x}", [128, TILES, 192]) for x in "qkv")
     t.gap = r.place("j_gap", [128, 2, 640], F32)
@@ -32,6 +31,7 @@
     t.pt = [r.place(f"j_pt{i}", [128, D]) for i in range(2)]
     t.diag = [r.place(f"j_diag{i}", [128, 128]) for i in range(2)]
     t.low, t.sum, t.inv = ([r.place(f"j_{x}{i}", [128, 1], F32) for i in range(2)] for x in ("low", "sum", "inv"))
+    t.x = [r.place(f"j_x{i}", [128, D]) for i in range(6)]
 def _rows(p, r):
     n, rows = p.part.name, p.part.rows
     p.mix = r.place(f"j_mix_{n}", [128, 8, rows])
~~~

The x tiles then span 56576 to 65792 of jina_attn, so sd15_rows from 57344 covers them alone and j_p0 ends at 51264. The bad read should be gone. The kernel likely passes, though the later granite order and the gated loads were not read in full.

~~~text
tile_stack_jina_sd15_granite350.py: 35 modules, 1406 lines
Relative error of output 0 in the simulator: 3.980e-03
Relative error of output 1 in the simulator: 7.099e-03
Relative error of output 2 in the simulator: 7.398e-03
1 passed
~~~

The fix was run again with one part left out at a time (lines of the changed kernel):
- src/jina/plan.py:20: needed; without it: E   AssertionError: j_x1: 68864 bytes, the region has 67584
- src/jina/plan.py:35: needed; without it: E   AttributeError: 'types.SimpleNamespace' object has no attribute 'x'. Did you mean: 'xo'?

## Why

The change put the turn of the last rest unit, u[8] in _jina and u[5] in _sd15, behind norm.layer(first_job) in src/schedule.py and left its scores in _jina. That unit has b = 0, so its probabilities lie in j_p0, which by src/jina/plan.py, src/sd15/plan.py and the map in src/common/arena.py shared bytes with s_w. center in src/common/norm.py wrote s_w before mm.turn read j_p0, and the run stopped on that read as potentially conflicting with s_w. With the x tiles placed last in jina_attn and the new order kept, the kernel passed. In these versions, j_p0 sharing bytes with s_w held while the last turn stood ahead of the norm and failed with it behind; behind it, the turn held once s_w shared bytes with x tiles, last read in j_turn_x, instead.

Read before the verdict: src/common/arena.py:1-50, src/jina/plan.py:1-50, src/sd15/plan.py:1-30, docs/trainium-docs/programming-models/02-tile.md:112-190, src/jina/attend.py:1-79, src/sd15/own.py:1-77, src/jina/config.py:1-22, src/sd15/config.py:1-12, src/common/norm.py:1-51, src/jina/mixer.py:1-55.
